# Will this change to a Trainium2 kernel pass its check?

The kernel runs 3 model parts in a row (qwen306, citri, f5) on the 8 cores of one Trainium2 chip. It is written with Tile and Bass and kept as a source tree under src/, which a build step joins into one file. The check builds it, runs it in the instruction-level simulator with the race detector on, and compares the outputs with a reference. The source before the change passes.

## The change

~~~diff
--- a/src/citri/config.py
+++ b/src/citri/config.py
@@ -8,6 +8,6 @@
 POSITIONS = 640
 EPS = 1e-6
 AHEAD = (3, 7)
-WARM = {"pool": (2, 4), "gate": (0, 6)}
+WARM = {"pool": (0, 2), "gate": (0, 6)}
 EDGE = 52
 
--- a/src/citri/gate.py
+++ b/src/citri/gate.py
@@ -27,15 +27,11 @@
         for i in range(CT):
             m = self.k.nc.tensor.matmul(self.acc, t["g16"][:, i : i + 1].to_broadcast([128, 128]), t[f"cy{i // 3}"][:, i % 3, :], start=False, stop=i == CT - 1)
         s.ends_at(s.pe(m), self.k.arena.psum[0], *(t[x] for x in ("cx0", "cx1", "cy0", "cy1", "g16", "dg1")), self.k.consts.ones)
-def gate(k, b, fill, during=None, behind=None):
+def gate(k, b, fill, behind=None):
     nc, t, c, ar = k.nc, k.t, k.consts, k.arena
     n = COLS[b]
     with Section(k, f"citri_gate{b}") as s:
-        if b:
-            during(s)
-            x, yb, rest = t["x1"][:, :, 2 : 2 + n], t["yb"][:, :, 0:n], t["cen"][:, :, 0:n]
-            ready = s.dve(nc.vector.tensor_tensor(out=rest, in0=yb, in1=x, op=ALU.add))
-        else:
+        if b == 0:
             last_column(k, s, 1)
             ahead = Ahead(k, s)
             s.sp.need(ahead.conv(0))
@@ -49,7 +45,10 @@
         z = ar.bank(4)[0:96, 16:17]
         s.dve.need(s.pe(chain(s, z, [(cols(w.t, i, 96), t["pool16"][:, i : i + 1]) for i in range(CT)])))
         m = s.dve(nc.vector.tensor_scalar(out=t["z16"][0:96, :], in0=z, scalar1=c.col(f"b_sq{b}")[0:96, :], scalar2=0.0, op0=ALU.add, op1=ALU.max))
-        if b == 0:
+        if b:
+            x, yb, rest = t["x1"][:, :, 2 : 2 + n], t["yb"][:, :, 0:n], t["cen"][:, :, 0:n]
+            ready = s.dve(nc.vector.tensor_tensor(out=rest, in0=yb, in1=x, op=ALU.add))
+        else:
             ahead.conv(1)
         s.pe.need(m)
         gate, at = ar.bank(4)[:, 24:30], c.where[f"b_ex{b}"][1]
--- a/src/f5/attention.py
+++ b/src/f5/attention.py
@@ -3,7 +3,7 @@
 from src.common.norm import rstd_diagonal, spread
 from src.common.order import Section
 from src.common.warm import warm
-from src.f5.setup import scale_weights
+from src.f5.setup import prepare, scale_weights
 from src.f5.config import EPS, KT, QT, SCALE, WARM, source
 ALU, ACT = mybir.AluOpType, mybir.ActivationFunctionType
 def centre(k):
@@ -14,17 +14,18 @@
 def norm(k, rows, fill):
     nc, f, ar = k.nc, k.f, k.arena
     with Section(k, "f5_norm") as s:
-        k.late.project(s, "up", 2, 4)
+        biases = prepare(k, s)
         sq = s.act(nc.scalar.activation(f["sq"][:, 0:6, :], f["hS"][:], ACT.Square))
         rest = rstd_diagonal(k, s, [f["sq"][:, i % 6, :] for i in range(KT)], [sq] * KT, 64, 1.0, EPS, 7, f["rs"], f["dg"])
         next(rest)
-        k.late.product(s, 2, 4)
-        take = rows(s)
+        biases()
+        k.late.project(s, "up", 2, 4)
         wide, m = spread(k, s, f["dg"], 64, 7, next(rest))
         s.act.need(m)
         m = s.act(nc.scalar.copy(f["rsS"][:], wide))
         s.ends_at(m, f["rsS"], f["sq"], ar.psum[3], f["hS"])
-        take()
+        k.late.product(s, 2, 4)
+        rows(s)()
         nc.scalar.preload_act_table(ACT.Exp)
         marks = [s.dve(nc.vector.tensor_scalar(out=f["xb"][:, i, :], in0=k.t["y1T"][:, source(i), 0:64], scalar1=f["mb"][:, i : i + 1], scalar2=None, op0=ALU.add)) for i in range(KT)]
         s.ends_at(marks[-1], f["xb"], f["mb"], k.t["y1T"])
--- a/src/f5/setup.py
+++ b/src/f5/setup.py
@@ -67,11 +67,14 @@
     for j in range(3):
         m = chain(s, acc[:, j : j + 1], [(cols(w[:, kk, :], j), f["sh16"][:, kk : kk + 1]) for kk in range(KT)])
     shifted = s.pe(m)
-    s.dve.need(derived(k, s), shifted)
-    for j, (n, scale) in enumerate((("q", 1.0), ("k", SCALE), ("v", 1.0))):
-        m = s.dve(nc.vector.tensor_scalar(out=f["bias"][:, j : j + 1], in0=acc[:, j : j + 1], scalar1=c.col(f"f5_b_{n}"), scalar2=scale, op0=ALU.add, op1=ALU.mult))
-    s.ends_at(m, f["bias"], k.arena.psum[1], c.cols[2])
+    derived(k, s)
     s.ends_at(shifted, f["sh16"], item.t)
+    def biases():
+        s.dve.need(shifted)
+        for j, (n, scale) in enumerate((("q", 1.0), ("k", SCALE), ("v", 1.0))):
+            m = s.dve(nc.vector.tensor_scalar(out=f["bias"][:, j : j + 1], in0=acc[:, j : j + 1], scalar1=c.col(f"f5_b_{n}"), scalar2=scale, op0=ALU.add, op1=ALU.mult))
+        s.ends_at(m, f["bias"], k.arena.psum[1], c.cols[2])
+    return biases
 def scale_weights(k, s):
     nc, f, m = k.nc, k.f, None
     item = k.stream.use(s, "fqkv")[0]
--- a/src/schedule.py
+++ b/src/schedule.py
@@ -70,7 +70,7 @@
         block(k, 1)
         k.stream.fill("fwo1")
         sums(k, x)
-        gate(k, 1, None, lambda s: setup.prepare(k, s), lambda s, i, ready: setup.mean(k, s, i, ready))
+        gate(k, 1, None, lambda s, i, ready: setup.mean(k, s, i, ready))
         f5_attention.centre(k)
         x.gather_each(entry[0], sem=1)
         f5_attention.norm(k, lambda s: citri_output.own_rows(k, s), "fup3")
~~~

## Review

The change moves setup.prepare from gate into norm and splits the bias write off. This look opens src/f5/setup.py: which tiles, banks and waits do prepare and derived use?

~~~text
$ cat -n src/f5/setup.py | sed -n '1,80p'
1	from concourse import mybir
2	from src.common.mm import blocks, chain, cols, turn_blocks
3	from src.f5.config import GATE_A, GATE_M, KT, SCALE, SCALE_A, SCALE_M, SHIFT_A
4	ALU, ACT = mybir.AluOpType, mybir.ActivationFunctionType
5	def load(k, s):
6	    for j, n in enumerate(("f5_cos", "f5_sin")):
7	        m = s.dma(k.loads[2], k.f["cnat"][:, j], k.ins[n].rearrange("(i p) f -> p i f", p=128))
8	    s.ends_at(m, k.f["cnat"])
9	def tables(k, s):
10	    nc, f, ar = k.nc, k.f, k.arena
11	    a = s.pool(nc.gpsimd.memset(f["turn"][:], 0.0))
12	    b = s.pool(nc.gpsimd.memset(f["spread"][:], 0.0))
13	    s.pool.need(a, b)
14	    for odd, fill in ((1, 1.0), (0, -1.0)):
15	        half = f["turn"][:].rearrange("p (i e) -> p i e", e=2)[:, :, odd]
16	        turn = s.pool(nc.gpsimd.affine_select(out=half, in_=half, pattern=[[-2, 64]], compare_op=ALU.not_equal, fill=fill, base=odd - 1, channel_multiplier=1))
17	    wide = f["spread"][:].rearrange("p (h i e) -> p h i e", h=2, e=2)
18	    spread = s.pool(nc.gpsimd.affine_select(out=wide, in_=wide, pattern=[[0, 2], [-1, 32], [0, 2]], compare_op=ALU.not_equal, fill=1.0, base=0, channel_multiplier=1))
19	    s.dve.need(s.pe(turn_blocks(s, ar.bank16(7), [f["cnat"][:, j, i, :] for j in range(2) for i in range(4)])))
20	    m = s.dve(nc.vector.tensor_copy(f["c32"][:].rearrange("p j n -> p (j n)"), ar.bank16(7)[0:32, :]))
21	    for j, n in enumerate(("cosT", "sinT")):
22	        yield
23	        s.pe.need(m, spread)
24	        s.dve.need(s.pe(nc.tensor.matmul(ar.bank(7), f["spread"][:], f["c32"][:, j, :], start=True, stop=True)))
25	        m = s.dve(nc.vector.tensor_copy(f[n][:], ar.bank(7)))
26	    s.ends_at(turn, f["turn"])
27	    s.ends_at(m, f["spread"], f["cnat"], f["c32"], f["cosT"], f["sinT"], ar.psum[3])
28	def silu_cond(k, s):
29	    nc, f, cond = k.nc, k.f, k.consts.span("f5_cond")
30	    m = s.act(nc.scalar.activation(f["th"][:], cond, ACT.Tanh, scale=0.5))
31	    s.dve.need(m)
32	    m = s.dve(nc.vector.scalar_tensor_tensor(out=f["th"][:], in0=f["th"][:], scalar=1.0, in1=cond, op0=ALU.add, op1=ALU.mult))
33	    s.dve.need(m)
34	    m = s.dve(nc.vector.tensor_scalar(out=f["sc16"][:], in0=f["th"][:], scalar1=0.5, scalar2=None, op0=ALU.mult))
35	    s.ends_at(m, f["th"], f["sc16"], k.consts.cols[2])
36	    return m
37	def modulate(k, s, acc, ready):
38	    f = k.f
39	    s.pe.need(ready)
40	    w = [k.stream.use(s, f"fmod{j}") for j in range(2)]
41	    s.pe.need(*[loaded for _, loaded in w])
42	    for i in range(6):
43	        m = chain(s, acc[:, i : i + 1], [(cols(blocks(w[kk // 4][0].t, 4)[:, kk % 4, :], i), f["sc16"][:, kk : kk + 1]) for kk in range(KT)])
44	    last = s.pe(m)
45	    for j in range(2):
46	        k.stream.free(s, f"fmod{j}", last)
47	    s.ends_at(last, f["sc16"])
48	    return last
49	def keep(k, s, acc, done):
50	    s.dve.need(done)
51	    m = s.dve(k.nc.vector.tensor_tensor(out=k.f["modS"][:], in0=acc, in1=k.consts.span("f5_b_mod"), op=ALU.add))
52	    s.ends_at(m, k.f["modS"], k.consts.cols[2])
53	    return m
54	def derived(k, s):
55	    nc, f, c = k.nc, k.f, k.consts
56	    for j, (scale, gate, bias) in enumerate(((SCALE_A, GATE_A, "f5_b_o"), (SCALE_M, GATE_M, "f5_b_down"))):
57	        nc.vector.tensor_scalar(out=f["mod1"][:, 8 * j : 8 * j + 8], in0=f["mod"][:, 8 * scale : 8 * scale + 8], scalar1=1.0, scalar2=None, op0=ALU.add)
58	        m = s.dve(nc.vector.tensor_tensor(out=f["mb"][:, 8 * j : 8 * j + 8], in0=f["mod"][:, 8 * gate : 8 * gate + 8], in1=c.span(bias), op=ALU.mult))
59	    s.ends_at(m, f["mod"], f["mod1"], f["mb"], c.cols[2])
60	    return m
61	def prepare(k, s):
62	    nc, f, c = k.nc, k.f, k.consts
63	    item, loaded = k.stream.use(s, "fqkv")
64	    w, acc = blocks(item.t, KT), k.arena.bank(3)
65	    sh = s.dve(nc.vector.tensor_copy(f["sh16"][:], f["mod"][:, 8 * SHIFT_A : 8 * SHIFT_A + 8]))
66	    s.pe.need(loaded, sh)
67	    for j in range(3):
68	        m = chain(s, acc[:, j : j + 1], [(cols(w[:, kk, :], j), f["sh16"][:, kk : kk + 1]) for kk in range(KT)])
69	    shifted = s.pe(m)
70	    s.dve.need(derived(k, s), shifted)
71	    for j, (n, scale) in enumerate((("q", 1.0), ("k", SCALE), ("v", 1.0))):
72	        m = s.dve(nc.vector.tensor_scalar(out=f["bias"][:, j : j + 1], in0=acc[:, j : j + 1], scalar1=c.col(f"f5_b_{n}"), scalar2=scale, op0=ALU.add, op1=ALU.mult))
73	    s.ends_at(m, f["bias"], k.arena.psum[1], c.cols[2])
74	    s.ends_at(shifted, f["sh16"], item.t)
75	def scale_weights(k, s):
76	    nc, f, m = k.nc, k.f, None
77	    item = k.stream.use(s, "fqkv")[0]
78	    w, gain = blocks(item.t, KT), lambda i: f["mod1"][:, i : i + 1]
79	    for i in range(6):
80	        if i < 2:
~~~

The lines showed prepare taking fqkv from the stream, accumulating in bank(3), writing sh16, mod1, mb and bias, and ending psum[1]. This look asks, in src/f5/attention.py, which banks and tiles norm and its neighbours use around the moved parts, and how ends_at is placed.

~~~text
$ cat -n src/f5/attention.py | sed -n '1,75p'
1	from concourse import mybir
2	from src.common.mm import blocks, chain, cols, turn_blocks
3	from src.common.norm import rstd_diagonal, spread
4	from src.common.order import Section
5	from src.common.warm import warm
6	from src.f5.setup import scale_weights
7	from src.f5.config import EPS, KT, QT, SCALE, WARM, source
8	ALU, ACT = mybir.AluOpType, mybir.ActivationFunctionType
9	def centre(k):
10	    nc, f, ar = k.nc, k.f, k.arena
11	    with Section(k, "f5_centre") as s:
12	        m = s.dve(nc.vector.scalar_tensor_tensor(out=f["hS"][:], in0=ar.bank(2)[:, 0:64].unsqueeze(1).to_broadcast([128, 6, 64]), scalar=-1.0, in1=k.t["y1T"][:, :, 0:64], op0=ALU.mult, op1=ALU.add))
13	        s.ends_at(m, f["hS"], ar.psum[1], k.t["y1T"])
14	def norm(k, rows, fill):
15	    nc, f, ar = k.nc, k.f, k.arena
16	    with Section(k, "f5_norm") as s:
17	        k.late.project(s, "up", 2, 4)
18	        sq = s.act(nc.scalar.activation(f["sq"][:, 0:6, :], f["hS"][:], ACT.Square))
19	        rest = rstd_diagonal(k, s, [f["sq"][:, i % 6, :] for i in range(KT)], [sq] * KT, 64, 1.0, EPS, 7, f["rs"], f["dg"])
20	        next(rest)
21	        k.late.product(s, 2, 4)
22	        take = rows(s)
23	        wide, m = spread(k, s, f["dg"], 64, 7, next(rest))
24	        s.act.need(m)
25	        m = s.act(nc.scalar.copy(f["rsS"][:], wide))
26	        s.ends_at(m, f["rsS"], f["sq"], ar.psum[3], f["hS"])
27	        take()
28	        nc.scalar.preload_act_table(ACT.Exp)
29	        marks = [s.dve(nc.vector.tensor_scalar(out=f["xb"][:, i, :], in0=k.t["y1T"][:, source(i), 0:64], scalar1=f["mb"][:, i : i + 1], scalar2=None, op0=ALU.add)) for i in range(KT)]
30	        s.ends_at(marks[-1], f["xb"], f["mb"], k.t["y1T"])
31	        s.ends_at(s.dve(nc.vector.memset(f["V"][:], 1.0)), f["V"])
32	        scale_weights(k, s)
33	        for half, bank in ((0, 5), (1, 3)):
34	            k.late.down(s, half, bank)
35	            if half:
36	                s.sp.need(k.late.marks["down", 1][1])
37	                k.stream.pump(s, fill)
38	            k.late.take(s, half, bank)
39	def qkv(k):
40	    with Section(k, "f5_qkv") as s:
41	        project_qkv(k, s)
42	def project_qkv(k, s):
43	    nc, f, c, ar = k.nc, k.f, k.consts, k.arena
44	    item, loaded = k.stream.use(s, "fqkv")
45	    s.pe.need(loaded)
46	    rstd = f["rsA"][:].rearrange("p r t -> p (r t)")
47	    biased, out = [], []
48	    def project(j, k0=0, k1=6):
49	        return chain(s, ar.bank(j), [(cols(blocks(item.t, KT)[:, kk, :], j), f["hA"][:, :, kk, :]) for kk in range(k0, k1)], first=not k0, more=k1 < 6)
50	    def bias(j, m, scale):
51	        s.dve.need(m)
52	        n = s.dve(nc.vector.tensor_tensor(out=f["qn"][:, j, :], in0=ar.bank(j), in1=rstd, op=ALU.mult))
53	        s.act.need(n)
54	        biased.append(s.act(nc.scalar.activation(f["qb"][:, j, :], f["qn"][:, j, :], ACT.Identity, bias=f["bias"][:, j : j + 1], scale=scale)))
55	        return n
56	    def turn(j):
57	        s.pe.need(biased[j])
58	        return s.pe(nc.tensor.matmul(ar.bank(3 + j), f["turn"][:], f["qb"][:, j, :], start=True, stop=True))
59	    def rope(j, turned):
60	        s.dve.need(biased[j])
61	        a = s.dve(nc.vector.tensor_tensor(out=f["t1"][:, j, :], in0=f["qb"][:, j, :], in1=f["cosT"][:], op=ALU.mult))
62	        s.dve.need(turned)
63	        b = s.dve(nc.vector.tensor_tensor(out=f["t2"][:, j, :], in0=ar.bank(3 + j), in1=f["sinT"][:], op=ALU.mult))
64	        s.dve.need(a, b)
65	        out.append(s.dve(nc.vector.tensor_tensor(out=f["qkT"][:, j, :], in0=f["t1"][:, j, :], in1=f["t2"][:, j, :], op=ALU.add)))
66	    ready = [s.pe(project(j)) for j in range(2)]
67	    s.sp.need(ready[0])
68	    k.stream.pump(s, "fdown1")
69	    for j, scale in enumerate((1.0, SCALE)):
70	        bias(j, ready[j], scale)
71	    project(2, 0, 3)
72	    turned = [turn(0)]
73	    ready.append(s.pe(project(2, 3, 6)))
74	    turned.append(turn(1))
75	    k.stream.free(s, "fqkv", ready[2])
~~~

The lines of src/f5/setup.py leave the order of sections open. This look asks, in src/schedule.py, in which order the sections, stream fills and gathers around gate, centre and norm are issued.

~~~text
$ cat -n src/schedule.py | sed -n '1,80p'
1	from src.citri import output as citri_output
2	from src.citri import halo
3	from src.citri import plan as cplan
4	from src.citri.gate import gate
5	from src.citri.mix import block, sums
6	from src.common.arena import KEEP
7	from src.common.exchange import exchange
8	from src.common.kit import DVE, POOL, SP
9	from src.f5 import attention as f5_attention
10	from src.f5 import mlp as f5_mlp
11	from src.f5 import output as f5_output
12	from src.f5 import plan as fplan
13	from src.f5 import setup
14	from src.f5.config import SENDS
15	from src.qwen306 import late
16	from src.qwen306 import mlp as qmlp
17	from src.qwen306 import output as qwen_output
18	from src.qwen306 import plan as qplan
19	from src.qwen306.attention import Woven
20	from src.qwen306.config import EARLY
21	from src.qwen306.oproj import own_x
22	from src.qwen306.start import start, vectors
23	def plans(k):
24	    plan = k.arena.plan
25	    k.q = plan(qplan.TABLE, "q") | plan(qplan.IN_RING, "q", 0)
26	    k.t = plan(cplan.TABLE, "c") | plan(cplan.IN_RING, "c", 0)
27	    k.f = plan(fplan.TABLE, "f") | plan(fplan.KEPT, "f", KEEP)
28	    blocks, (mod, rest) = cplan.loads(k.ins), fplan.loads(k.ins)
29	    k.stream.plan([*qplan.loads(k.ins), *blocks[0], *mod], long=qplan.FIRST)
30	    k.stream.plan(blocks[1], cplan.PLACES)
31	    k.stream.plan(rest, fplan.PLACES)
32	    k.late = late.Late(k)
33	def run(k):
34	    plans(k)
35	    qwen(k)
36	    citri(k)
37	    f5(k)
38	def qwen(k):
39	    q = k.q
40	    start(k)
41	    k.rank(POOL)
42	    k.stream.fill("down0")
43	    vectors(k)
44	    with exchange(k, q["mixRB"][:], q["mixRA"][:], sems=2) as x:
45	        Woven(k).run()
46	        k.stream.fill("cup02")
47	        own_x(k)
48	        for sem, half in enumerate("BA"):
49	            x.all_to_all([tuple(q[f"mix{side}{half}"][:].rearrange("p r h t -> p r (h t)") for side in "RS")], "R p S f -> S p R f", sem=sem)
50	    k.rank(DVE)
51	    k.rank(SP)
52	    qmlp.own_pass(k)
53	    with exchange(k, q["partR0"][:], q["partR1"][:], k.t["eA"][:], sems=3) as x:
54	        qmlp.partner_pass(k, x)
55	        qmlp.finish(k)
56	        k.stream.fill("cse1")
57	        halo.gather(k, x, 2)
58	def citri(k):
59	    t, f = k.t, k.f
60	    mod = (f["mod"][:].rearrange("p (r f) -> p r f", r=8), f["modS"][:], "R p f -> S p R f")
61	    with exchange(k, t["parts"][:], mod[0], sems=2) as x:
62	        block(k, 0)
63	        k.stream.fill("cup12")
64	        sums(k, x)
65	        x.all_gather(mod, sem=1)
66	    gate(k, 0, "fup0")
67	    k.stream.fill("fup1")
68	    entry = [(f["hA"][:].rearrange("p r k t -> p r (k t)"), f["hS"][:].rearrange("p k t -> p (k t)"), "R p f -> S p R f"), (f["rsA"][:], f["rsS"][:], "R p f -> S p R f")]
69	    with exchange(k, t["parts"][:], *(out for out, _, _ in entry), sems=3) as x:
70	        block(k, 1)
71	        k.stream.fill("fwo1")
72	        sums(k, x)
73	        gate(k, 1, None, lambda s: setup.prepare(k, s), lambda s, i, ready: setup.mean(k, s, i, ready))
74	        f5_attention.centre(k)
75	        x.gather_each(entry[0], sem=1)
76	        f5_attention.norm(k, lambda s: citri_output.own_rows(k, s), "fup3")
77	        x.gather_each(entry[1], sem=2, wait=True)
78	def f5(k):
79	    f, q, rows = k.f, k.q, (citri_output.rows(k), qwen_output.rows(k, 0, EARLY))
80	    with exchange(k, f["mA"][:], q["partRL"][:], *(out[:, 1:] for move in rows for out, _ in move), sems=4) as x:
~~~

Those lines put norm behind centre, which ends psum[1] (attention.py 13), and by the diff norm now calls prepare. Hazards to follow: bank(3) order, rows and own_rows, mb read after derived, fqkv. This look asks how src/common/order.py treats a Section, need and ends_at.

~~~text
$ cat -n src/common/order.py | sed -n '1,80p'
1	from typing import NamedTuple
2	class Mark(NamedTuple):
3	    lane: object
4	    n: int
5	class Lane:
6	    def __init__(self, engine, sem):
7	        self.engine, self.sem, self.n, self.seen = engine, sem, 0, {}
8	    def __call__(self, inst):
9	        inst.then_inc(self.sem, 1)
10	        self.n += 1
11	        return Mark(self, self.n)
12	    def need(self, *marks):
13	        for m in marks:
14	            if m is not None and self.seen.get(m.lane, 0) < m.n:
15	                self.engine.wait_ge(m.lane.sem, m.n)
16	                self.seen[m.lane] = m.n
17	class Section:
18	    def __init__(self, kit, name):
19	        self.kit, self.name, nc = kit, name, kit.nc
20	        self.pe = Lane(nc.tensor, kit.sems["pe"])
21	        self.act = Lane(nc.scalar, kit.sems["act"])
22	        self.dve = Lane(nc.vector, kit.sems["dve"])
23	        self.pool = Lane(nc.gpsimd, kit.sems["pool"])
24	        self.sp = Lane(nc.sync, kit.sems["sp"])
25	        self.dmas, self.ends, self.done = {}, {}, {}
26	    def __enter__(self):
27	        self.guard = self.kit.tc.tile_critical(name=self.name, done=self.done)
28	        self.guard.__enter__()
29	        return self
30	    def dma(self, sem, out, in_, engine=None):
31	        lane = self.dmas.setdefault(id(sem), Lane(None, sem))
32	        (engine or self.kit.nc.sync).dma_start(out=out, in_=in_).then_inc(sem, 16)
33	        lane.n += 16
34	        return Mark(lane, lane.n)
35	    def ends_at(self, mark, *tensors):
36	        for t in tensors:
37	            self.ends[id(t)] = (t, mark)
38	    def __exit__(self, *exc):
39	        if exc[0] is None:
40	            for t, mark in self.ends.values():
41	                self.done.setdefault((mark.lane.sem, mark.n), []).append(t[:])
42	            for lane in (self.pe, self.act, self.dve, self.pool, self.sp, *self.dmas.values()):
43	                if lane.n:
44	                    self.done.setdefault((lane.sem, lane.n), [])
45	        return self.guard.__exit__(*exc)
~~~

The earlier lines showed project, product, down and take being called on k.late in norm with bank numbers 4, 5 and 3, but not what they do there. This look asks which tiles and waits src/qwen306/late.py uses for them.

~~~text
$ cat -n src/qwen306/late.py | sed -n '1,80p'
1	from concourse import mybir
2	from src.common.mm import blocks, chain, cols, turn_blocks
3	from src.common.order import Section
4	from src.qwen306.config import EARLY, HT, KT, LATE
5	ALU, ACT = mybir.AluOpType, mybir.ActivationFunctionType
6	N = 2 * LATE
7	class Late:
8	    def __init__(self, k):
9	        self.k, self.marks = k, {}
10	    def mark(self, s, key, mark):
11	        self.marks[key] = s, mark
12	        return mark
13	    def need(self, s, lane, *keys):
14	        lane.need(*(m for of, m in map(self.marks.get, keys) if of is s))
15	    def four(self, bank):
16	        return self.k.arena.bank(bank)[:, 0 : 4 * N]
17	    def sil(self, g):
18	        return self.k.q[f"silL{g % 2}"]
19	    def project(self, s, name, g, bank):
20	        k, h = self.k, self.k.q["h2L"]
21	        item, loaded = k.stream.use(s, f"{name}{g}")
22	        s.pe.need(loaded)
23	        for i in range(4):
24	            m = chain(s, cols(k.arena.bank(bank), i, N), [(cols(blocks(item.t, KT)[:, kk, :], i), h[:, :, kk, :]) for kk in range(KT)])
25	        m = self.mark(s, (name, g), s.pe(m))
26	        k.stream.free(s, f"{name}{g}", m)
27	        s.ends_at(m, h, k.arena.psum[bank // 2])
28	        return m
29	    def silu(self, s, g, bank):
30	        nc, sil = self.k.nc, self.sil(g)
31	        self.need(s, s.act, ("gate", g))
32	        m = s.act(nc.scalar.activation(sil[:], self.four(bank), ACT.Tanh, scale=0.5))
33	        s.dve.need(m)
34	        m = self.mark(s, ("silu", g), s.dve(nc.vector.scalar_tensor_tensor(out=sil[:], in0=sil[:], scalar=1.0, in1=self.four(bank), op0=ALU.add, op1=ALU.mult)))
35	        s.ends_at(m, sil, self.k.arena.psum[bank // 2])
36	        return m
37	    def product(self, s, g, bank):
38	        hid = self.k.q["hidL"]
39	        self.need(s, s.dve, ("up", g), ("silu", g))
40	        m = s.dve(self.k.nc.vector.scalar_tensor_tensor(out=hid[:, 4 * g : 4 * g + 4, :].rearrange("p k n -> p (k n)"), in0=self.sil(g)[:], scalar=0.5, in1=self.four(bank), op0=ALU.mult, op1=ALU.mult))
41	        s.ends_at(m, hid, self.sil(g), self.k.arena.psum[bank // 2])
42	        return m
43	    def down(self, s, half, bank):
44	        k, hid = self.k, self.k.q["hidL"]
45	        items = [k.stream.use(s, f"down{j}")[0].t for j in range(HT // 4)]
46	        for i in range(4):
47	            pairs = [(cols(blocks(items[kk // 4], 4)[:, kk % 4, :], 4 * half + i), hid[:, kk, :]) for kk in range(HT)]
48	            m = chain(s, cols(k.arena.bank(bank), i, N), pairs)
49	        m = self.mark(s, ("down", half), s.pe(m))
50	        for j in range(HT // 4):
51	            k.stream.free(s, f"down{j}", m)
52	        s.ends_at(m, hid)
53	    def take(self, s, half, bank):
54	        nc, q, four = self.k.nc, self.k.q, slice(4 * half, 4 * half + 4)
55	        acc = self.four(bank).rearrange("p (k n) -> p k n", k=4)
56	        self.need(s, s.act, ("down", half))
57	        m = s.act(nc.scalar.copy(q["partSL"][:, four, :], acc[:, :, LATE:N]))
58	        s.ends_at(m, q["partSL"])
59	        s.dve.need(m)
60	        m = s.dve(nc.vector.tensor_tensor(out=q["xL"][:, four, :], in0=acc[:, :, 0:LATE], in1=q["xL"][:, four, :], op=ALU.add))
61	        s.ends_at(m, q["xL"], self.k.arena.psum[bank // 2])
62	def rows(k, s, lo, hi, bank, ready=None):
63	    nc, q = k.nc, k.q
64	    s.pe.need(ready)
65	    wide = k.arena.bank16(bank)
66	    done = s.pe(turn_blocks(s, wide, [q["y0T"][:, kk, 0:hi] for kk in range(KT)]))
67	    s.ends_at(done, q["y0T"], k.consts.ident)
68	    def take():
69	        s.act.need(done)
70	        m = s.act(nc.scalar.copy(q["y0all"][lo:hi, 0], wide[lo:hi, :]))
71	        s.ends_at(m, q["y0all"], k.arena.psum[bank // 2])
72	        return m
73	    return take
74	def finish(k):
75	    nc, q = k.nc, k.q
76	    with Section(k, "qwen_late") as s:
77	        m = s.dve(nc.vector.tensor_tensor(out=q["y0T"][:, :, EARLY:128], in0=q["xL"][:], in1=q["partRL"][:], op=ALU.add))
78	        s.ends_at(m, q["xL"], q["partRL"])
79	        rows(k, s, 64, 128, 6, m)()
~~~

The lines of src/f5/setup.py up to 80 ended inside scale_weights, and mean was not shown. This look asks what scale_weights writes in the fqkv tile and which bank mean accumulates in.

~~~text
$ cat -n src/f5/setup.py | sed -n '75,120p'
75	def scale_weights(k, s):
76	    nc, f, m = k.nc, k.f, None
77	    item = k.stream.use(s, "fqkv")[0]
78	    w, gain = blocks(item.t, KT), lambda i: f["mod1"][:, i : i + 1]
79	    for i in range(6):
80	        if i < 2:
81	            s.dve.need(m)
82	            m = s.dve(nc.vector.tensor_scalar(out=f["wt"][:], in0=w[:, i + 6, :], scalar1=gain(i + 6), scalar2=None, op0=ALU.mult))
83	            s.dve.need(m)
84	            m = s.dve(nc.vector.scalar_tensor_tensor(out=w[:, i, :], in0=w[:, i, :], scalar=gain(i), in1=f["wt"][:], op0=ALU.mult, op1=ALU.add))
85	        else:
86	            m = s.dve(nc.vector.tensor_scalar(out=w[:, i, :], in0=w[:, i, :], scalar1=gain(i), scalar2=None, op0=ALU.mult))
87	    s.ends_at(m, item.t, f["wt"], f["mod1"])
88	def mean(k, s, i, ready):
89	    s.pe.need(ready)
90	    for again in range(1 + (i < 2)):
91	        m = k.nc.tensor.matmul(k.arena.bank(2)[:, 0:64], k.consts.ones[:], k.t["y1T"][:, i, 0:64], start=i + again == 0, stop=i == 5)
92	    s.ends_at(s.pe(m), k.arena.psum[1], k.consts.ones)
~~~

src/qwen306/late.py lines 44 to 49 showed down reading hidL on PE without a PE wait, while line 40 has DVE write hidL in product, which now comes after spread. This look asks which waits rstd_diagonal and spread place on PE and DVE in src/common/norm.py.

~~~text
$ cat -n src/common/norm.py | sed -n '1,80p'
1	from concourse import mybir
2	from src.common.warm import warm
3	ALU = mybir.AluOpType
4	def mean_over_width(k, s, acc, tiles, ready):
5	    for i, t in enumerate(tiles):
6	        s.pe.need(ready[i * len(ready) // len(tiles)] if ready else None)
7	        m = k.nc.tensor.matmul(acc, k.consts.ones[:], t, start=i == 0, stop=i == len(tiles) - 1)
8	    return s.pe(m)
9	def rstd_diagonal(k, s, squares, ready, n, back, eps, bank, rs, diag, idle=0, spare=None):
10	    nc, c = k.nc, k.consts
11	    sums = k.arena.bank(bank)[0 : squares[0].shape[1], 0:1]
12	    for i, t in enumerate(squares):
13	        s.pe.need(ready[i])
14	        m = nc.tensor.matmul(sums, t, c.ones[:, 0:1], start=i == 0, stop=i == len(squares) - 1)
15	    m = s.pe(m)
16	    s.ends_at(m, c.ones)
17	    s.dve.need(m)
18	    warm(k, s, idle, spare)
19	    m = s.dve(nc.vector.tensor_scalar(out=rs[0:n, :], in0=sums[0:n, :], scalar1=back, scalar2=eps, op0=ALU.mult, op1=ALU.add))
20	    s.pool.need(m)
21	    m = s.pool(nc.gpsimd.tensor_tensor(out=rs[0:n, :], in0=rs[0:n, :], in1=c.minus_half[0:n, :], op=ALU.pow))
22	    s.ends_at(m, c.minus_half)
23	    yield m
24	    s.dve.need(m)
25	    m = s.dve(nc.vector.tensor_scalar(out=diag[0:n, 0:n], in0=c.ident32[0:n, 0:n], scalar1=rs[0:n, :], scalar2=None, op0=ALU.mult))
26	    s.ends_at(m, rs, c.ident32)
27	    yield m
28	def spread(k, s, diag, n, bank, ready):
29	    wide = k.arena.bank(bank)[:, 0:n]
30	    s.pe.need(ready)
31	    m = s.pe(k.nc.tensor.matmul(wide, k.consts.ones32[0:n, :], diag[0:n, 0:n], start=True, stop=True))
32	    s.ends_at(m, diag, k.consts.ones32, k.arena.psum[bank // 2])
33	    return wide, m
34	def spread_rstd(k, s, squares, ready, n, back, eps, bank, rs, diag, idle=0, spare=None):
35	    _, m = rstd_diagonal(k, s, squares, ready, n, back, eps, bank, rs, diag, idle, spare)
36	    return spread(k, s, diag, n, bank, m)
~~~

The lines of src/qwen306/late.py did not show what rows in norm does, since the caller passes citri_output.own_rows. This look asks which engines, bank and waits own_rows uses in src/citri/output.py.

~~~text
$ cat -n src/citri/output.py | sed -n '1,60p'
1	from concourse import mybir
2	from src.common import kit
3	from src.citri.config import CT
4	from src.common.mm import turn_blocks
5	from src.qwen306 import late
6	from src.qwen306.config import EARLY
7	from src.qwen306.output import put
8	ACT = mybir.ActivationFunctionType
9	def own_rows(k, s):
10	    nc, t, c, ar = k.nc, k.t, k.consts, k.arena
11	    qwen = late.rows(k, s, 0, EARLY, 1)
12	    turned = s.pe(turn_blocks(s, ar.bank16(6), [t["y1T"][:, i, :] for i in range(CT)]))
13	    s.ends_at(turned, c.ident)
14	    def take():
15	        qwen()
16	        s.act.need(turned)
17	        m = s.act(nc.scalar.copy(t["y1all"][0:88, 0], ar.bank16(6)[0:88, 0:768]))
18	        s.ends_at(m, t["y1all"], ar.psum[3])
19	    return take
20	def rows(k):
21	    y = k.t["y1all"]
22	    return [(y[lo:hi], y[lo:hi, 0]) for lo, hi in ((0, 64), (72, 88))]
23	def store(k):
24	    nc, t, out = k.nc, k.t, k.outs[1]
25	    with k.tc.If(k.rank(kit.SP) == 0):
26	        for first, n, slot in ((0, 64, 0), (512, 16, 72)):
27	            put(nc, out[first : first + 8 * n, :].rearrange("(r t) d -> t r d", t=n), t["y1all"][slot : slot + n])
~~~

Whether chain or turn_blocks place waits of their own is not shown so far. This look asks what src/common/mm.py does on PE in chain, cols, blocks and turn_blocks.

~~~text
$ cat -n src/common/mm.py | sed -n '1,60p'
1	def chain(s, acc, pairs, ready=None, first=True, more=False):
2	    for i, (lhs, rhs) in enumerate(pairs):
3	        if ready:
4	            s.pe.need(ready[i])
5	        m = s.kit.nc.tensor.matmul(acc, lhs, rhs, start=first and i == 0, stop=not more and i == len(pairs) - 1)
6	    return m
7	def blocks(t, k):
8	    return t[:].rearrange("p (k n) -> p k n", k=k)
9	def cols(ap, i, n=128):
10	    return ap[:, n * i : n * i + n]
11	def turn_blocks(s, bank, sources):
12	    at = 0
13	    for x in sources:
14	        rows, width = x.shape[1], x.shape[0]
15	        m = s.kit.nc.tensor.transpose(bank[0:rows, at : at + width], x, s.kit.consts.ident[0:width, 0:width])
16	        at += width
17	    return m
~~~

src/common/mm.py shows chain waiting only when ready is given and turn_blocks not waiting at all, and own_rows passes no ready mark to late.rows. The wait for diag, which PE gets in spread, now precedes product. src/qwen306/late.py showed product writing four blocks a group, with the value of HT still unread. This look asks what HT is in src/qwen306/config.py.

~~~text
$ cat -n src/qwen306/config.py | sed -n '1,20p'
1	D, TOK, HEAD, HID = 1024, 1024, 128, 3072 // 2
2	TILES = TOK // 128
3	KT = D // 128
4	OT = 2048 // 128
5	HT = HID // 128
6	GROUPS = HID // 512
7	EPS = 1e-6
8	SCALE = 0.088388348
9	A_TILES, B_TILES = (3, 4, 5, 6), (7, 0, 1, 2)
10	EARLY, LATE = 80, 48
11	WARM = 6
12	WARM_START = 4
~~~

Whether accesses inside one tile_critical section get any automatic wait decides the hidL hazard, and order.py showed only guard and done. This look asks where docs describe tile_critical.

~~~text
$ grep -rnE tile_critical docs
(library or docs, not printed)
~~~

docs/trainium-docs/programming-models/02-tile.md line 118 leaves the order among the instructions of one critical body to the kernel, with no wait from Tile between them, and HT is 12. The hidL hazard also turns on any PE wait between diag and down. This look asks where pe.need stands in the whole of src/.

~~~text
$ grep -rnE 'pe\.need\(' src
src/citri/mix.py:42:    s.pe.need(own)
src/citri/mix.py:92:            s.pe.need(items[g][1])
src/citri/mix.py:119:            s.pe.need(spreaded)
src/citri/mix.py:154:            s.pe.need(summed[g], downs[g][1])
src/citri/mix.py:171:        s.pe.need(m)
src/citri/gate.py:22:                self.s.pe.need(None if first else self.got[i // 3])
src/citri/gate.py:26:        s.pe.need(ready)
src/citri/gate.py:48:        s.pe.need(m)
src/citri/gate.py:54:        s.pe.need(m)
src/qwen306/mlp.py:22:            s.pe.need(loaded, *([read[j - 2], prod[j - 2]] if j > 1 else []))
src/qwen306/late.py:22:        s.pe.need(loaded)
src/qwen306/late.py:64:    s.pe.need(ready)
src/qwen306/qkv.py:47:        s.pe.need(self.ev_t.get(i - 2))
src/qwen306/qkv.py:102:        s.pe.need(self.ev_t[i], self.ev_q.get(i - 3))
src/qwen306/qkv.py:106:            s.pe.need(self.scaled[name] if i >= EAGER else None)
src/qwen306/qkv.py:145:        s.pe.need(self.roped[i], self.ev_r.get(i - 1))
src/qwen306/oproj.py:47:    s.pe.need(xo)
src/common/mm.py:4:            s.pe.need(ready[i])
src/common/norm.py:6:        s.pe.need(ready[i * len(ready) // len(tiles)] if ready else None)
src/common/norm.py:13:        s.pe.need(ready[i])
src/common/norm.py:30:    s.pe.need(ready)
src/common/consts.py:47:        s.pe.need(*ready)
src/common/attend.py:13:        self.s.pe.need(*ready)
src/common/attend.py:20:        s.pe.need(self.exp[2 * t], self.exp[2 * t + 1])
src/common/attend.py:23:            s.pe.need(*(self.back[o][b // 4] for o in (t - 1, t - 2) if o in self.back and len(self.back[o]) > b // 4))
src/common/attend.py:43:        s.pe.need(self.out.get(t - 2), *self.back[t], *(self.spare() if t == 1 else ()))
src/common/attend.py:46:                s.pe.need(*self.free(kt))
src/common/attend.py:55:        s.pe.need(self.scaled[t])
src/f5/mlp.py:27:    s.pe.need(*[x for _, x in wo])
src/f5/mlp.py:69:        s.pe.need(items[g][1])
src/f5/mlp.py:118:            s.pe.need(gelu[kk // 4], downs[kk // 4][1])
src/f5/mlp.py:122:        s.pe.need(y[part])
src/f5/mlp.py:132:            s.pe.need(gelu[1])
src/f5/setup.py:23:        s.pe.need(m, spread)
src/f5/setup.py:39:    s.pe.need(ready)
src/f5/setup.py:41:    s.pe.need(*[loaded for _, loaded in w])
src/f5/setup.py:66:    s.pe.need(loaded, sh)
src/f5/setup.py:89:    s.pe.need(ready)
src/f5/attention.py:45:    s.pe.need(loaded)
src/f5/attention.py:57:        s.pe.need(biased[j])
(46 lines in all)
~~~

The pe.need list, taken with the lines of norm's callees, shows no pe.need that takes effect in norm after spread. The run is to show whether the unordered hidL read decides the result.

## Verdict

1. The change moves prepare into f5_norm, delays its bias writes, and moves product and own_rows behind spread.
2. Before, DVE issued product (attention.py 21) ahead of diag. PE waited for diag's higher DVE count in spread (norm.py 30), so that wait also covered product's write of hidL.
3. Now diag precedes product. Product writes hidL blocks 8 to 11 (late.py 40, g = 2, four blocks), and down reads all 12 (late.py 47; HT = 1536 / 128) on PE. Behind spread, own_rows passes no ready mark to late.rows, turn_blocks waits for nothing, scale_weights is DVE work, and down drops the mark from stream.use. PE has no wait for product, and Tile adds none between instructions of the body. This hazard likely fires.
4. Bank 3: biases stands before diag on DVE, so PE's diag wait orders its reads before down's half 1. This hazard is closed.
5. fqkv: DVE waits for a PE count later than shifted's (norm.py 17) before scale_weights overwrites the weights on DVE. This hazard is closed.
6. mb and mod1 lost derived's direct wait. The Pool power waits for a later DVE count (norm.py 20) and DVE waits for Pool (24), which likely covers both.
7. Step 3 weighs most: PE reads hidL unordered with DVE's write, which the detector likely reports.

Forecast: data race.

## The check

~~~text
tile_stack_qwen306_citri_f5.py: 34 modules, 2129 lines
E   concourse.bass_interp.WorkerRaceCondition: Worker process crashed during simulation: 1 (exit code 1), 2 (exit code 1), 3 (exit code 1), 4 (exit code 1), 5 (exit code 1), 6 (exit code 1), 7 (exit code 1), 8 (exit code 1)
E   Worker 1 raised bass_rust.RaceCondition: Single-core race (core 0)
E   READ(timed_kernel/q_hidL_165) without proper synchronization with prior op WRITE(timed_kernel/q_hidL_165) which is DVE instruction #358, but this READ is only synchronized with DVE instructions through #357.
E   Prior Instruction I-5957 : DVE TensorScalarPtr wait:S[lane_act]>=155 out=[dt.bfloat16@timed_kernel/q_hidL_165_set+768:[[1152, 128], [1, 384]]] in=[dt.float32@timed_kernel/q_silL0_166_set:[[384, 128], [1, 384]], 0.5, dt.float32@pair2_set:[[1024, 128], [1, 384]]] op0=AluOpType.mult reverse0=False op1=AluOpType.mult reverse1=False apply_transpose=False is_tensor_scalar_addr=False is_scalar_tensor_tensor=True is_tensor_tensor_scan=False negate_second_output=False  update:S[lane_dve]++1 layer=timed_kernel
E   Current Instruction I-6005 :  PE Matmult out=[dt.float32@pair2_set+512:[[1024, 128], [1, 96]]] in=[dt.bfloat16@timed_kernel/q_hidL_165_set+768:[[1152, 128], [1, 96]], dt.bfloat16@timed_kernel/w_down2_272_set:[[4096, 128], [1, 128]]] start_tensor_calc=False stop_tensor_calc=False tile_size=(128, 128) tile_position=(0, 0)  layer=timed_kernel
E   Prior WRITE AP: PhysicalAccessPattern(ap=[[1152, 128], [1, 384]], offset=768, dtype=dt.bfloat16, dynamic_ap_info=None, memref='timed_kernel/q_hidL_165', memsetref='timed_kernel/q_hidL_165_set', shape_register=None, bass_ap=None)
E   Current READ AP: PhysicalAccessPattern(ap=[[1152, 128], [1, 96]], offset=768, dtype=dt.bfloat16, dynamic_ap_info=None, memref='timed_kernel/q_hidL_165', memsetref='timed_kernel/q_hidL_165_set', shape_register=None, bass_ap=None)
E   Shadow view of prior WRITE:2342
E   Shadow view of current READ:2369
E   Prior Instruction Traceback:
E     File "test_sim_stack_qwen306_citri_f5.py", line 1161, in test_tile_stack_qwen306_citri_f5
E       _rtest()
E     File "test_sim_stack_qwen306_citri_f5.py", line 867, in test_tile_stack_qwen306_citri_f5
E       _ret = tile_stack_qwen306_citri_f5_kernel(tc, ins, outs)
E     File "src/main.py:12, in tile_stack_qwen306_citri_f5_kernel
E       schedule__run(common_kit__Kit(tc, ins, outs, stack))
E     File "src/schedule.py:36, in schedule__run
E       schedule__citri(k)
E     File "src/schedule.py:76, in schedule__citri
E       f5_attention__norm(k, lambda s: citri_output__own_rows(k, s), "fup3")
E     File "src/f5/attention.py:27, in f5_attention__norm
E       k.late.product(s, 2, 4)
E     File "src/qwen306/late.py:40, in product
E       m = s.dve(self.k.nc.vector.scalar_tensor_tensor(out=hid[:, 4 * g : 4 * g + 4, :].rearrange("p k n -> p (k n)"), in0=self.sil(g)[:], scalar=0.5, in1=self.four(bank), op0=qwen306_late__ALU.mult, op1=qwen306_late__ALU.mult))
E   Current Instruction Traceback:
E     File "test_sim_stack_qwen306_citri_f5.py", line 1161, in test_tile_stack_qwen306_citri_f5
E       _rtest()
E     File "test_sim_stack_qwen306_citri_f5.py", line 867, in test_tile_stack_qwen306_citri_f5
E       _ret = tile_stack_qwen306_citri_f5_kernel(tc, ins, outs)
E     File "src/main.py:12, in tile_stack_qwen306_citri_f5_kernel
E       schedule__run(common_kit__Kit(tc, ins, outs, stack))
E     File "src/schedule.py:36, in schedule__run
E       schedule__citri(k)
E     File "src/schedule.py:76, in schedule__citri
E       f5_attention__norm(k, lambda s: citri_output__own_rows(k, s), "fup3")
E     File "src/f5/attention.py:35, in f5_attention__norm
E       k.late.down(s, half, bank)
E     File "src/qwen306/late.py:48, in down
E       m = common_mm__chain(s, common_mm__cols(k.arena.bank(bank), i, qwen306_late__N), pairs)
E     File "src/common/mm.py:5, in common_mm__chain
E       m = s.kit.nc.tensor.matmul(acc, lhs, rhs, start=first and i == 0, stop=not more and i == len(pairs) - 1)
E   caused by RuntimeError: in instruction I-6005: OpDebugInfo(OpDebugInfoData { op_name: None, tensorizer_id: None, filename: Some("tile_stack_qwen306_citri_f5.py"), lineno: Some(230), bass_funcname: Some("common_mm__chain"), kernel_name: Some("test_tile_stack_qwen306_citri_f5:timed_kernel"), 
E   (The other workers' errors are in this exception's `raised`, and on stderr.)
1 failed
~~~

## Finding the cause

The run answered the open question: PE instruction I-6005 in down reads the 96 elements of hidL from element 768 while ordered with DVE only through #357, and product is #358. This look asks how src/f5/attention.py stands with the change, for the place of the missing wait.

~~~text
$ cat -n src/f5/attention.py | sed -n '14,42p'
14	def norm(k, rows, fill):
15	    nc, f, ar = k.nc, k.f, k.arena
16	    with Section(k, "f5_norm") as s:
17	        biases = prepare(k, s)
18	        sq = s.act(nc.scalar.activation(f["sq"][:, 0:6, :], f["hS"][:], ACT.Square))
19	        rest = rstd_diagonal(k, s, [f["sq"][:, i % 6, :] for i in range(KT)], [sq] * KT, 64, 1.0, EPS, 7, f["rs"], f["dg"])
20	        next(rest)
21	        biases()
22	        k.late.project(s, "up", 2, 4)
23	        wide, m = spread(k, s, f["dg"], 64, 7, next(rest))
24	        s.act.need(m)
25	        m = s.act(nc.scalar.copy(f["rsS"][:], wide))
26	        s.ends_at(m, f["rsS"], f["sq"], ar.psum[3], f["hS"])
27	        k.late.product(s, 2, 4)
28	        rows(s)()
29	        nc.scalar.preload_act_table(ACT.Exp)
30	        marks = [s.dve(nc.vector.tensor_scalar(out=f["xb"][:, i, :], in0=k.t["y1T"][:, source(i), 0:64], scalar1=f["mb"][:, i : i + 1], scalar2=None, op0=ALU.add)) for i in range(KT)]
31	        s.ends_at(marks[-1], f["xb"], f["mb"], k.t["y1T"])
32	        s.ends_at(s.dve(nc.vector.memset(f["V"][:], 1.0)), f["V"])
33	        scale_weights(k, s)
34	        for half, bank in ((0, 5), (1, 3)):
35	            k.late.down(s, half, bank)
36	            if half:
37	                s.sp.need(k.late.marks["down", 1][1])
38	                k.stream.pump(s, fill)
39	            k.late.take(s, half, bank)
40	def qkv(k):
41	    with Section(k, "f5_qkv") as s:
42	        project_qkv(k, s)
~~~

The lines show product at 27, behind spread at 23, and down at 35 with no PE wait between them. This run is to show whether a PE wait on product's own mark, set after scale_weights, ends the race on hidL and lets the check finish.

The race detector names PE matmul I-6005 (late.py 48 through mm.py 5), reading hidL from element 768, and DVE instruction #358, product (late.py 40), which writes 384 elements from there on. The read is ordered through DVE #357 at most. In attention.py the wait of PE for diag in spread, line 23, is the last wait that the kernel itself gives PE ahead of down at line 35. The change moved product from before spread to line 27, so diag's count no longer includes product's. Neither own_rows nor late.down gives PE a wait for DVE, and Tile adds no waits between instructions of one body. Keeping product's mark and giving it to PE before the first down should restore the order, while spread and the transposes still start without waiting for product.

~~~diff
--- a/src/f5/attention.py
+++ b/src/f5/attention.py
@@ -24,13 +24,14 @@
         s.act.need(m)
         m = s.act(nc.scalar.copy(f["rsS"][:], wide))
         s.ends_at(m, f["rsS"], f["sq"], ar.psum[3], f["hS"])
-        k.late.product(s, 2, 4)
+        made = k.late.product(s, 2, 4)
         rows(s)()
         nc.scalar.preload_act_table(ACT.Exp)
         marks = [s.dve(nc.vector.tensor_scalar(out=f["xb"][:, i, :], in0=k.t["y1T"][:, source(i), 0:64], scalar1=f["mb"][:, i : i + 1], scalar2=None, op0=ALU.add)) for i in range(KT)]
         s.ends_at(marks[-1], f["xb"], f["mb"], k.t["y1T"])
         s.ends_at(s.dve(nc.vector.memset(f["V"][:], 1.0)), f["V"])
         scale_weights(k, s)
+        s.pe.need(made)
         for half, bank in ((0, 5), (1, 3)):
             k.late.down(s, half, bank)
             if half:
~~~

The check will likely pass: PE waits for product's count before down reads hidL, and that count does not depend on down, so no cycle opens. The remaining doubt is mb, read on DVE behind the Pool wait rather than behind its own mark.

~~~text
tile_stack_qwen306_citri_f5.py: 34 modules, 2130 lines
Relative error of output 0 in the simulator: 3.196e-03
Relative error of output 1 in the simulator: 3.697e-03
Relative error of output 2 in the simulator: 4.524e-03
1 passed
~~~

The fix was run again with one part left out at a time (lines of the changed kernel):
- src/f5/attention.py:27: needed; without it: E   NameError: name 'made' is not defined
- src/f5/attention.py:34: needed; without it: E   concourse.bass_interp.WorkerRaceCondition: Worker process crashed during simulation: 1 (exit code 1), 2 (exit code 1), 3 (exit code 1), 4 (exit code 1), 5 (exit code 1), 6 (exit code 1), 7 (exit c

## Why

In f5_norm the change moved k.late.product behind spread in src/f5/attention.py. Product writes blocks 8 to 11 of hidL on DVE, and late.down reads all twelve blocks on PE but gives PE no wait. Before, PE's wait for diag in spread was for a DVE count later than product's and so covered that write. In the changed kernel diag precedes product, and the RaceCondition names product's hidL write as DVE instruction #358, while the PE read in down is synchronized only through #357. Adding s.pe.need(made), with product's mark, before down made the check pass; without that line the run ended in WorkerRaceCondition again.

In these runs, PE's hidL read held when PE had waited for a DVE count that included product's write, through the later diag or product's own mark, and raced when that count stopped short of it.

Read before the verdict: src/f5/setup.py:1-80, src/f5/attention.py:1-75, src/schedule.py:1-80, src/common/order.py:1-80, src/qwen306/late.py:1-80, src/f5/setup.py:75-120, src/common/norm.py:1-80, src/citri/output.py:1-60, src/common/mm.py:1-60, src/qwen306/config.py:1-20.
